# Will this change to a Trainium2 kernel pass its check?

The kernel runs 3 model parts in a row (retnet, t5enc, opt) on the 8 cores of one Trainium2 chip. It is written with Tile and Bass and kept as a source tree under src/, which a build step joins into one file. The check builds it, runs it in the instruction-level simulator with the race detector on, and compares the outputs with a reference. The source before the change passes.

## The change

~~~diff
--- a/src/common/memory.py
+++ b/src/common/memory.py
@@ -17,10 +17,11 @@
     "retnet.keep": (183392, 14368),
     "retnet.x_own": (197760, 3072),
     "retnet.early": (200832, 11328),
-    "retnet+t5enc.rows": (0, 24576, "landing start_low"),
+    "retnet+t5enc.rows": (24576, 24576, "landing start_high"),
     "retnet+t5enc.own": (197760, 3072, "x_own"),
-    "t5enc.xy": (0, 24576, "rows"),
-    "t5enc.main": (24576, 49152),
+    "t5enc.near": (0, 24576),
+    "t5enc.xy": (24576, 24576, "rows"),
+    "t5enc.far": (49152, 24576),
     "t5enc.w_gate": (98304, 20480),
     "t5enc.w_up": (118784, 20480),
     "t5enc.w_down": (139264, 20480),
--- a/src/retnet/config.py
+++ b/src/retnet/config.py
@@ -24,11 +24,11 @@
 qa2 qb2 qc2 M0 s1 fade1 qd2 pv1 ln1 rope2 gate1 qk3 T1 s2 fade2 f0 rope3
 v3 V3 pv2 ln2 gate2 m1 s3 fade3 g3 G3 M2 pv3 ln3 gate3
 qa4 qb4 qc4 M3 qd4 rope4 v4 V4 s4 fade4 g4 G4 pv4 ln4
-qk5 gate4 M4 rope5 O0 v5 V5 X0 O1 s5 fade5 g5 G5 X1
+qk5 gate4 M4 rope5 O0 L0 v5 V5 X0 O1 L1 s5 fade5 g5 G5 X1
 """
-ORDER_LAST_MIX = "pv5 ln5 o2 gate5 r2 T5"
+ORDER_LAST_MIX = "pv5 ln5 o2 L2 gate5 r2 T5"
 ORDER_FFN = "O3 X2 U0 X3 O4 H0 U1 X4 O5 t1 X5 h1"
-ORDER_DOWN = "U2 U3 H2 U4 H3 U5 H4 D0 H5 L0 R0 D1 R1 D2 R2 D3 R3 D4 R4 D5 R5"
+ORDER_DOWN = "U2 U3 H2 U4 H3 U5 H4 D0 H5 R0 D1 R1 D2 R2 D3 R3 D4 R4 D5 R5"
 def input_shard_spec():
     by_column = dict.fromkeys(("w_q", "w_k", "w_v", "w_g", "w_o", "w_up", "w_down"), (None, EVERY))
     return {**by_column, "g_m": (EVERY,), "log_decay": (EVERY,)}
--- a/src/retnet/layer.py
+++ b/src/retnet/layer.py
@@ -34,19 +34,21 @@
             self.sent_x = block.sent["x_t"]
             row_stats(self)
             fade_table(self)
-    def attention(self):
+    def attention(self, more):
         arrive = [t[:] for t in (*self.mr, *(self.x1r[b] for b in EARLY))]
+        steps = {**self.steps(), **more}
         with self.exchange.block(len(arrive), arrive, stream="mix") as self.mix_block:
-            run(ORDER_ATTN, self.steps())
-            run(ORDER_LAST_MIX, self.steps())
+            run(ORDER_ATTN, steps)
+            run(ORDER_LAST_MIX, steps)
     def feed_forward(self, more):
+        steps = {**self.steps(), **more}
         late = range(len(EARLY), NB)
         arrive = [t[:] for t in (*(self.x1r[b] for b in late), *self.hr)]
         with self.exchange.block(len(arrive) + 1, arrive, stream="ffn") as self.ffn_block:
             share_mix(self, NB - 1)
-            run(ORDER_FFN, self.steps())
+            run(ORDER_FFN, steps)
         with self.exchange.block(NB + 1, self.rows.blocks, stream="rows") as self.rows_block:
-            run(ORDER_DOWN, {**self.steps(), **more})
+            run(ORDER_DOWN, steps)
     def load_later(self, _):
         self.stream.start_all("retnet.", after=self.sent_x)
     def all_sent(self):
--- a/src/schedule.py
+++ b/src/schedule.py
@@ -8,7 +8,7 @@
 from src.t5enc.layer import T5Encoder
 BLOCKS = 6
 OPT_BLOCKS = 3
-UNDER_RETNET = (("g_a", "w_kqv"),)
+UNDER_RETNET = ("w_k",), ("w_q",), ("w_v", "g_a")
 UNDER_T5ENC = ("first_gb", "bias", "vrow", "own_gb"), ("k.0", "q.0", "v.0", "o.0")
 def run_all(tc, ins, outs):
     with ExitStack() as stack:
@@ -28,8 +28,9 @@
         with tc.manual_schedule():
             retnet.start()
             program.rank(tc.nc.vector)
-            retnet.attention()
-            retnet.feed_forward(ahead("t5enc", UNDER_RETNET, retnet))
+            under_retnet = ahead("t5enc", UNDER_RETNET, retnet)
+            retnet.attention(under_retnet)
+            retnet.feed_forward(under_retnet)
             program.rank(tc.nc.scalar)
             stream.start_all("t5enc.bias")
             t5enc.start()
--- a/src/t5enc/config.py
+++ b/src/t5enc/config.py
@@ -14,11 +14,12 @@
 N_WIDE = 3
 SSQ_GROUPS = ((0,), (1,), (2, 3), (4, 5))
 N_HID = 4
-WK_O, XT_O, WQ_O, WV_O = 0, 8192, 32768, 40960
-MIX_O = 0
-HID_O = (24576, 34816, 0, 10240)
-XYRAW_O = 45056
-MAIN = 49152
+NEAR, NEAR_OF = 8192, "kqv"
+FAR, XYRAW_O = 24576, 20480
+HID_AT = (
+    (("far", 0, 0, 5),), (("far", 10240, 0, 5),),
+    ((0, 0, 0, 3), (2, 0, 3, 5)), ((1, 0, 0, 3), (2, 4096, 3, 5)),
+)
 SN_O = 0
 PB_O = SN_O + N_SN * T * 4
 PT_O = 0
--- a/src/t5enc/ffn.py
+++ b/src/t5enc/ffn.py
@@ -3,10 +3,11 @@
 from src.common.section import Done
 from src.common.tensor import product
 from src.common.views import cut
-from src.t5enc.config import DC, HID_O, KT_D, NF, NT, N_HID, N_WIDE
+from src.t5enc.config import DC, HID_AT, KT_D, NF, NT, N_HID, N_WIDE
 from src.t5enc.wo import ffn_columns, ssq_group, xy_view
-def hid_view(L, i):
-    return cut(L.main, HID_O[i % N_HID], [8, NF * P])
+def hid_views(L, i):
+    tile = lambda which: L.far if which == "far" else L.near[which]
+    return [(j0, j1, cut(tile(which), at, [8, (j1 - j0) * P])) for which, at, j0, j1 in HID_AT[i % N_HID]]
 def hid_column(L, i, j):
     return L.hid[i % 3][:, j * P:(j + 1) * P]
 def gate_and_up(L, bank, i, j):
@@ -60,18 +61,21 @@
                 act.wait(nc.vector, j)
                 mul.step(gate(L, i, j - 1, L.gu[(j - 1) % 3], L.gl[(j - 1) % 3]))
 def send_hid(L, i):
-    L.block.gather(("hid", i), hid_view(L, i), L.hid[i % 3][:])
+    for j0, j1, view in hid_views(L, i):
+        L.block.gather(("hid", i), view, L.hid[i % 3][:, j0 * P:j1 * P])
     L.nc.gpsimd.nop()
-    L.hid_seen = L.block.arrive(("hid", i), [hid_view(L, i)])
+    L.hid_seen = L.block.arrive(("hid", i), [view for _, _, view in hid_views(L, i)])
     L.block.forget_own_send(("hid", i), L.hid_seen)
 def down(L, i):
-    nc, bank, hid = L.nc, L.bank(), hid_view(L, i)
+    nc, bank = L.nc, L.bank()
+    hid = {j: (view, j - j0) for j0, j1, view in hid_views(L, i) for j in range(j0, j1)}
     for m in range(2):
         pair = (L.xyraw[:, m, i * P:(i + 1) * P], L.consts.ident[:])
         product(nc, bank[:, m * P:(m + 1) * P], [pair], first=m == 0, last=False, side_by_side=True)
     for k in range(8 * NF):
         r, j = divmod(k, NF)
-        pair = (hid[:, r, j * P:(j + 1) * P], L.w_d[:, k, :])
+        view, at = hid[j]
+        pair = (view[:, r, at * P:(at + 1) * P], L.w_d[:, k, :])
         mm = product(nc, bank[:, 0:DC], [pair], first=False, last=k == 8 * NF - 1, side_by_side=True)
         L.block.forget_own_send(("hid", i), mm)
     L.made = [mm]
--- a/src/t5enc/layer.py
+++ b/src/t5enc/layer.py
@@ -3,7 +3,7 @@
 from src.common.program import Layer
 from src.common.section import Counter
 from src.t5enc.attn import attend, normalize, scores, softmax, transpose_mix, transpose_p
-from src.t5enc.config import ATTENTION, FEED_FORWARD, HAND_OVER, NF, NT, P, SSQ_GROUPS, START, XT_O
+from src.t5enc.config import ATTENTION, FEED_FORWARD, HAND_OVER, NF, NT, P, SSQ_GROUPS, START
 from src.t5enc.ffn import down, ffn_unit, ffn_up, send_hid, send_out, store_out
 from src.t5enc.loads import all_loads
 from src.t5enc.plan import place
@@ -34,8 +34,8 @@
         })
         late_constants(self)
     def run(self, more):
-        shared = [self.main[:, 0:XT_O // 2], *(landing[:] for landing in (*self.xy, *self.ssq))]
-        shared += [in_use(t) for t in (self.pass_a, self.pass_b)]
+        shared = [self.near[0][:], *(landing[:] for landing in (*self.xy, *self.ssq))]
+        shared += [self.far[:, 0:1], *(in_use(t) for t in (*self.near[1:], self.pass_a, self.pass_b))]
         with self.exchange.block(4 * NT + len(SSQ_GROUPS), shared) as self.block:
             self.bank = self.banks["attention"]
             run_order(ATTENTION, self.attention_steps())
--- a/src/t5enc/loads.py
+++ b/src/t5enc/loads.py
@@ -1,12 +1,13 @@
 from concourse import bass
 from src.common.names import P
 from src.common.stream import Load
-from src.t5enc.config import HEADS, NB, STRIP
+from src.t5enc.config import HEADS, NB, NEAR_OF, STRIP
 def all_loads(L):
     ins = L.ins
     loads = [Load("g_a", L.g_a, [(L.g_a[:], ins["g_a"][:].rearrange("(p j) -> p j", p=P))])]
     rows = lambda name: ins[name][:, :].rearrange("(p j) n -> p j n", p=P)
-    loads.append(Load("w_kqv", L.main, [(L.w_qkv["qkv".index(n)], rows(f"w_{n}")) for n in "kqv"]))
+    for tile, n in zip(L.near, NEAR_OF, strict=True):
+        loads.append(Load(f"w_{n}", tile, [(L.w_qkv["qkv".index(n)], rows(f"w_{n}"))]))
     for h in range(HEADS):
         loads.append(Load(f"bias{h}", L.bias[h], [(L.bias[h][:], bass.AP(ins["pos_bias"], h * NB, [[1, P], [1, STRIP]]))]))
     loads.append(Load("g_m", L.g_m, [(L.g_m[:], ins["g_m"][:].rearrange("(m p) -> p m", p=P))]))
--- a/src/t5enc/plan.py
+++ b/src/t5enc/plan.py
@@ -2,14 +2,14 @@
 from src.common.names import F32
 from src.common.views import cut
 from src.t5enc.config import (
-    DC, DH, FC, HEADS, JUNK_O, KT_D, MAIN, NF, NT, N_XY, P, SSQ_GROUPS, STRIP, T, WK_O, WQ_O, WV_O, XT_O, XYRAW_O,
+    DC, DH, FAR, FC, HEADS, JUNK_O, KT_D, NEAR, NEAR_OF, NF, NT, N_XY, P, SSQ_GROUPS, STRIP, T, XYRAW_O,
 )
 def place(L):
     a = L.arena
     L.xy = a.strip("t5enc.xy").tiles("xy", NT, [16 * P])
-    L.main = a.whole("t5enc.main", [MAIN // 2])
-    L.w_qkv = [cut(L.main, o, [KT_D, DC]) for o in (WQ_O, WK_O, WV_O)]
-    L.xt, L.xyraw = cut(L.main, XT_O, [KT_D, T]), cut(L.main, XYRAW_O, [2, T])
+    L.near, L.far = a.strip("t5enc.near").tiles("near", 3, [NEAR // 2]), a.whole("t5enc.far", [FAR // 2])
+    L.w_qkv = [cut(L.near[NEAR_OF.index(n)], 0, [KT_D, DC]) for n in "qkv"]
+    L.xt, L.xyraw = cut(L.far, 0, [KT_D, T]), cut(L.far, XYRAW_O, [2, T])
     L.junk = cut(L.pass_b, JUNK_O, [16 * P])
     L.w_g, L.w_u = (a.whole(f"t5enc.w_{n}", [KT_D, FC]) for n in ("gate", "up"))
     L.w_d, L.w_o = a.whole("t5enc.w_down", [8 * NF, DC]), a.whole("t5enc.w_o", [KT_D, DC])
--- a/src/t5enc/wo.py
+++ b/src/t5enc/wo.py
@@ -3,10 +3,10 @@
 from src.common.norm import fold, square
 from src.common.tensor import product, turn
 from src.common.views import cut
-from src.t5enc.config import KT_D, MIX_O, NT, N_XY, SSQ_GROUPS
+from src.t5enc.config import KT_D, NT, N_XY, SSQ_GROUPS
 from src.t5enc.start import row_broadcast, rows_of, rstd_of
 def mix_view(L, i):
-    return cut(L.main, MIX_O + 4096 * i, [8, 2 * P])
+    return cut(L.near[i // 2], i % 2 * 4096, [8, 2 * P])
 def xy_view(L, i):
     return L.xy[i][:].rearrange("p (r c) -> p r c", r=8)
 def ssq_group(i):
~~~

## Review

The diff moves retnet+t5enc.rows from offset 0 to 24576, t5enc.xy likewise, and splits t5enc.main into near at 0 and far at 49152. The hunk in memory.py shows part of a table with share names such as "landing start_high". Which regions of the first layer lie at 0 to 73728, and what do the third entries mean?

~~~text
$ cat -n src/common/memory.py | sed -n '1,80p'
1	SBUF = 212832
2	ALIGN = 32
3	MAP = {
4	    "consts.all": (212448, 384),
5	    "retnet.start_low": (0, 4096),
6	    "retnet.start_high": (24576, 24576),
7	    "retnet.landing": (0, 49152, "start_low start_high"),
8	    "retnet.w_o": (49152, 16384),
9	    "retnet.w_up": (65536, 16384),
10	    "retnet.attn": (81920, 20480),
11	    "retnet.proj": (102400, 56320),
12	    "retnet.tail": (81920, 24704, "attn proj"),
13	    "retnet.hidden": (109568, 49152, "proj"),
14	    "retnet.x_t": (158720, 24672),
15	    "retnet.w_down": (158720, 12288, "x_t"),
16	    "retnet.late_x1": (177152, 4096, "x_t"),
17	    "retnet.keep": (183392, 14368),
18	    "retnet.x_own": (197760, 3072),
19	    "retnet.early": (200832, 11328),
20	    "retnet+t5enc.rows": (0, 24576, "landing start_low"),
21	    "retnet+t5enc.own": (197760, 3072, "x_own"),
22	    "t5enc.xy": (0, 24576, "rows"),
23	    "t5enc.main": (24576, 49152),
24	    "t5enc.w_gate": (98304, 20480),
25	    "t5enc.w_up": (118784, 20480),
26	    "t5enc.w_down": (139264, 20480),
27	    "t5enc.w_o": (159744, 8192),
28	    "t5enc.small": (167936, 28672),
29	    "t5enc.bias": (200832, 11264),
30	    "t5enc.ffn": (200832, 11264, "bias"),
31	    "t5enc+opt.pass_a": (73728, 12288),
32	    "t5enc+opt.pass_b": (86016, 12288),
33	    "opt.region1": (0, 32768),
34	    "opt.low": (32768, 40960),
35	    "opt.mid": (86016, 12288, "pass_b"),
36	    "opt.region0": (98304, 32768),
37	    "opt.first_a": (131072, 8192),
38	    "opt.first_b": (159744, 4096),
39	    "opt.region2": (131072, 32768, "first_a first_b"),
40	    "opt.region3": (163840, 32768),
41	    "opt.first_stats": (196608, 1152),
42	    "opt.vectors": (197760, 3072),
43	    "opt.high": (200832, 11328),
44	}
45	BANKS = 8
46	BANK_MAP = {
47	    "retnet.all": (0, 8),
48	    "t5enc.low": (0, 4),
49	    "t5enc.start": (4, 4),
50	    "t5enc.scores": (4, 4, "start"),
51	    "t5enc.ffn": (4, 4, "start scores"),
52	    "opt.acc": (0, 5),
53	    "opt.s": (5, 2),
54	    "opt.t": (7, 1),
55	}
56	def check(plan, size, align):
57	    rows = [(*name.split("."), *row[:2], row[2].split() if len(row) > 2 else []) for name, row in plan.items()]
58	    for k, (layers, name, first, n, behind) in enumerate(rows):
59	        assert first % align == 0 and first + n <= size, f"{layers}.{name} does not fit"
60	        for others, other, start, m, _ in rows[:k]:
61	            together = set(layers.split("+")) & set(others.split("+"))
62	            assert not together or first >= start + m or start >= first + n or other in behind, f"{layers}.{name} lies on {other}"
63	check(MAP, SBUF, ALIGN)
64	check(BANK_MAP, BANKS, 1)
~~~

The table shows retnet.landing at 0 to 49152, retnet+t5enc.rows at 0 behind landing, and the checks compare regions of one layer alone (lines 60 to 62). The new t5enc.near at 0 therefore meets retnet.landing without a table check. Which tiles are placed in landing and rows, and where are mr, x1r and hr set and read?

~~~text
$ grep -rnE 'landing|\.mr\b|\.x1r\b|\.hr\b|start_low|start_high|\.rows\b|EARLY|rows_block|late_x1' src
src/retnet/stats.py:32:    nc.vector.reduce_sum(out=ss[:], in_=L.x1r[b][:, :, L.SUM:].bitcast(F32).rearrange("p c o -> p (c o)"), axis=AX.X)
src/retnet/config.py:9:EARLY = (0, 1)
src/retnet/layer.py:5:from src.retnet.config import EARLY, NB, NJ, ORDER_ATTN, ORDER_DOWN, ORDER_FFN, ORDER_LAST_MIX, P
src/retnet/layer.py:19:    rows_block: Block
src/retnet/layer.py:22:        self.rows, self.y = rows, own
src/retnet/layer.py:38:        arrive = [t[:] for t in (*self.mr, *(self.x1r[b] for b in EARLY))]
src/retnet/layer.py:43:        late = range(len(EARLY), NB)
src/retnet/layer.py:44:        arrive = [t[:] for t in (*(self.x1r[b] for b in late), *self.hr)]
src/retnet/layer.py:48:        with self.exchange.block(NB + 1, self.rows.blocks, stream="rows") as self.rows_block:
src/retnet/layer.py:54:        self.rows_block.has_read("sent", [self.y[:]])
src/retnet/attn.py:47:    L.mix_block.share(("mix", b), slots(L.mr[b][:]), rows(L.mixT[b][:]))
src/retnet/plan.py:3:from src.retnet.config import CW, DK, DV, EARLY, FIRST, GRANULES, H, LATER_W, NB, NE, NJ, T
src/retnet/plan.py:12:    s = a.strip("retnet.start_low")
src/retnet/plan.py:17:    s = a.strip("retnet.start_high")
src/retnet/plan.py:38:    L.x1_early = s.tiles("x1_", len(EARLY), [CW], F32)
src/retnet/plan.py:47:    L.x1r = s.tiles("x1r", len(EARLY), [CORES, NJ * P + 2], U16)
src/retnet/plan.py:52:    L.mr = a.strip("retnet.landing").tiles("mr", NB, [H, NE, P])
src/retnet/plan.py:57:    L.x1 = L.x1_early + a.strip("retnet.late_x1").tiles("x1_late", NB - len(EARLY), [CW], F32)
src/retnet/plan.py:58:    L.hr = a.strip("retnet.hidden").tiles("hr", NB, [CORES, NE, P])
src/retnet/plan.py:60:    L.x1r += s.tiles("x1r_late", NB - len(EARLY), [CORES, NJ * P + 2], U16)
src/retnet/ffn.py:8:from src.retnet.config import CW, DV, EARLY, H, NE, NJ
src/retnet/ffn.py:11:    product(L.nc, L.o_ps[b][:], [(L.mr[b][:, h, j, :], L.wo[:, h, j, :]) for h in range(H) for j in range(NE)])
src/retnet/ffn.py:22:    block = L.mix_block if b in EARLY else L.ffn_block
src/retnet/ffn.py:23:    block.share(("x1", b), L.x1r[b][:], L.x1s[b][:])
src/retnet/ffn.py:26:    x1 = lambda c, j: L.x1r[b][:, c, j * P:(j + 1) * P].bitcast(BF16)
src/retnet/ffn.py:34:    L.hid_seen = L.ffn_block.share(("hid", b), slots(L.hr[b][:]), rows(L.hidT[b][:]), sent="sent")
src/retnet/ffn.py:37:    pairs = [(L.hr[b][:, c, j, :], L.wdn[c // 2][:, c % 2, j, :]) for c in range(CORES) for j in range(NE)]
src/retnet/ffn.py:41:    L.rows.send(L.rows_block, ("rows", b), b, L.y[:, b, :], sent="sent")
src/retnet/ffn.py:42:    L.rows.arrive(L.rows_block, ("rows", b), b)
src/schedule.py:17:        rows_a = [t[:] for t in arena.strip("retnet+t5enc.rows").tiles("rows", BLOCKS, [D])]
src/common/memory.py:5:    "retnet.start_low": (0, 4096),
src/common/memory.py:6:    "retnet.start_high": (24576, 24576),
src/common/memory.py:7:    "retnet.landing": (0, 49152, "start_low start_high"),
src/common/memory.py:16:    "retnet.late_x1": (177152, 4096, "x_t"),
src/common/memory.py:20:    "retnet+t5enc.rows": (0, 24576, "landing start_low"),
src/opt/sums.py:54:        e = total(L, "d", layer, c, n, part, arrived[n], own, L.res[0][c], L.rows.in_place(c))
src/opt/sums.py:55:        sums.append(L.network.collect(f"out.{layer}.{c}.{n}", L.rows, c, half(n), [e]))
src/opt/sums.py:60:    emit = lambda: L.rows.store(c, half(n), (L.nc.sync, L.nc.scalar))
src/opt/layer.py:25:        self.rows = Rows(program, out, [rows(t[:]) for t in self.h], by_parity=True)
src/t5enc/layer.py:19:        self.x, self.xs, self.rows = x, own, rows
(48 lines in all)
~~~

The grep places mr in retnet.landing with NB tiles (src/retnet/plan.py line 52) and x1r, hr, x1 in other strips; the o_ps product reads mr (ffn.py line 11). Following the mr line of plan.py, what are the tile sizes, and which retnet tiles lie between 158720 and 200832, where t5enc.small with g_a may fall?

~~~text
$ cat -n src/retnet/plan.py | sed -n '1,68p'
1	from src.common.arena import Strip
2	from src.common.names import CORES, D, F32, P, U16
3	from src.retnet.config import CW, DK, DV, EARLY, FIRST, GRANULES, H, LATER_W, NB, NE, NJ, T
4	def place(L):
5	    a = L.arena
6	    L.bank = a.bank_ring("retnet.all")
7	    start(L, a)
8	    keep(L, a.strip("retnet.keep"))
9	    attention(L, a)
10	    feed_forward(L, a)
11	def start(L, a):
12	    s = a.strip("retnet.start_low")
13	    L.own = s.tile("own_rows", [2 * CW + 2], parts=1)
14	    L.ones = s.tile("ones", [P], parts=1)
15	    L.ga8 = s.tile("ga8", [CW], parts=CORES)
16	    L.xown = s.tile("xown", [LATER_W], U16)
17	    s = a.strip("retnet.start_high")
18	    L.xr = s.tile("xr", [len(FIRST), D])
19	    s.skip(4096)
20	    L.cs = [s.tile(n, [NB, P]) for n in ("cos_rows", "sin_rows")]
21	    L.gap = s.tile("gap", [T], F32)
22	    L.zero = s.tile("zero", [512])
23	    L.junk = s.tile("squares", [2 * CW])
24	    s = a.strip("retnet.proj")
25	    for name, n in (("wq", DK), ("wk", DK), ("wv", DV), ("wg", DV)):
26	        setattr(L, name, s.tile(name, [CORES, NJ, n]))
27	    L.turn = [s.tile(n, [NB, P]) for n in ("cosT", "sinT")]
28	    L.rope = [s.ring(f"rope{i}", [2, P], F32) for i in range(4)]
29	    s = a.strip("retnet.x_t")
30	    L.xT = [s.tile(f"xT{b}", [CORES, NJ, P]) for b in FIRST]
31	    L.xall = s.tile("xall", [CORES, LATER_W], U16)
32	def keep(L, s: Strip):
33	    L.small = {n: s.ring(n, [w], F32, bufs=2) for n, w in (
34	        ("bn", 6), ("mv", 2), ("ve", 1), ("negm", 1), ("rstd", 1), ("shift", 1), ("ss2", 1), ("mse2", 1), ("rs2", 1))}
35	    L.x1b_ring, L.x1_junk = s.ring("x1b", [CW], bufs=2), s.ring("x1_junk", [CW])
36	    L.mixT_ring, L.x1s_ring = s.ring("mixT", [NE, P], bufs=4), s.ring("x1s", [NJ * P + 2], U16, bufs=3)
37	    L.wdn3 = s.tile("wdn3", [2, NE, CW])
38	    L.x1_early = s.tiles("x1_", len(EARLY), [CW], F32)
39	    L.gaT = s.tile("gaT", [CORES, NJ], F32)
40	    L.cols = s.tile("own_cols", [2 * NJ + 1], F32)
41	    L.sums = s.tile("sums", [len(FIRST), GRANULES], F32)
42	    L.mse, L.rs, L.rv, L.leps, L.mse16 = (s.tile(n, [NB], F32) for n in ("mse", "rs", "rv", "leps", "mse16"))
43	    L.ss, L.ss_later = s.tile("ss", [len(FIRST)], F32), s.tile("ss_later", [NB - len(FIRST)], F32)
44	def attention(L, a):
45	    L.xs = a.whole("retnet.x_own", [NB, CW])
46	    s = a.strip("retnet.early")
47	    L.x1r = s.tiles("x1r", len(EARLY), [CORES, NJ * P + 2], U16)
48	    L.fade = s.tile("fade", [T], F32)
49	    s = a.strip("retnet.attn")
50	    L.qk, L.V = s.tiles("qk", NB, [2, 2, P]), s.tiles("V", NB, [DV])
51	    L.pT_ring, L.sg_ring, L.mixg_ring = s.ring("pT", [NB, P], bufs=2), s.ring("sg", [DV], bufs=3), s.ring("mixg", [DV], bufs=2)
52	    L.mr = a.strip("retnet.landing").tiles("mr", NB, [H, NE, P])
53	    L.wo = a.whole("retnet.w_o", [H, NE, CW])
54	def feed_forward(L, a):
55	    L.wup = a.whole("retnet.w_up", [CORES, NJ, DV])
56	    L.wdn = a.strip("retnet.w_down").tiles("wdn", 3, [2, NE, CW]) + [L.wdn3]
57	    L.x1 = L.x1_early + a.strip("retnet.late_x1").tiles("x1_late", NB - len(EARLY), [CW], F32)
58	    L.hr = a.strip("retnet.hidden").tiles("hr", NB, [CORES, NE, P])
59	    s = a.strip("retnet.tail")
60	    L.x1r += s.tiles("x1r_late", NB - len(EARLY), [CORES, NJ * P + 2], U16)
61	    L.hid_ring, L.hidT = s.ring("hid", [DV], bufs=2), s.tiles("hidT", NB, [NE, P])
~~~

The result of the earlier grep gave the place of mr but not the place of g_a, which the diff loads in the third group of UNDER_RETNET. The diff patches src/t5enc/plan.py, so that file decides it. Where does g_a lie, and what else lies there?

~~~text
$ cat -n src/t5enc/plan.py | sed -n '1,60p'
1	from src.common.arena import Strip, Turns
2	from src.common.names import F32
3	from src.common.views import cut
4	from src.t5enc.config import (
5	    DC, DH, FC, HEADS, JUNK_O, KT_D, MAIN, NF, NT, N_XY, P, SSQ_GROUPS, STRIP, T, WK_O, WQ_O, WV_O, XT_O, XYRAW_O,
6	)
7	def place(L):
8	    a = L.arena
9	    L.xy = a.strip("t5enc.xy").tiles("xy", NT, [16 * P])
10	    L.main = a.whole("t5enc.main", [MAIN // 2])
11	    L.w_qkv = [cut(L.main, o, [KT_D, DC]) for o in (WQ_O, WK_O, WV_O)]
12	    L.xt, L.xyraw = cut(L.main, XT_O, [KT_D, T]), cut(L.main, XYRAW_O, [2, T])
13	    L.junk = cut(L.pass_b, JUNK_O, [16 * P])
14	    L.w_g, L.w_u = (a.whole(f"t5enc.w_{n}", [KT_D, FC]) for n in ("gate", "up"))
15	    L.w_d, L.w_o = a.whole("t5enc.w_down", [8 * NF, DC]), a.whole("t5enc.w_o", [KT_D, DC])
16	    L.g_a, L.g_af = L.consts.spare.tile("g_a", [KT_D]), L.consts.spare.tile("g_af", [KT_D], F32)
17	    L.bias = a.strip("t5enc.bias").tiles("bias", HEADS, [STRIP])
18	    small(L, a.strip("t5enc.small"))
19	    feed_forward(L, a.strip("t5enc.ffn"))
20	    banks(L, a)
21	def small(L, s: Strip):
22	    t = s.tile
23	    L.qt, L.kt = t("qt", [2, T]), t("kt", [2, T])
24	    L.v = t("v", [NT, HEADS, DH + 1])
25	    L.rb = t("rb", [T], F32)
26	    L.xres = t("xres", [2, T])
27	    L.mixq, L.mixt = s.tiles("mixq", 2, [DC]), s.tiles("mixt", 2, [2 * P])
28	    L.xyp, L.sq = s.tiles("xyp", N_XY, [2 * P]), s.tiles("sq", N_XY, [2 * P])
29	    L.ssqcol = s.tiles("ssqcol", 2, [32])
30	    L.ssq = [t(f"ssq_in{n}", [8 * 32 * len(group)]) for n, group in enumerate(SSQ_GROUPS)]
31	    L.ssqrow = [t(f"ssqrow{n}", [32 * len(group)]) for n, group in enumerate(SSQ_GROUPS)]
32	    L.colf, L.rowf = t("colf", [32], F32), t("rowf", [32], F32)
33	    L.flip, L.g_m, L.ones = t("flip", [P]), t("g_m", [2]), t("ones", [1])
34	    L.ssx, L.rstd, L.split = t("ssx", [NT], F32), t("rstd", [NT], F32), t("split", [2 * NT])
35	    L.ssq2, L.rstd2, L.split2 = t("ssq2", [8 * NT], F32), t("rstd2", [NT], F32), t("split2", [2 * NT])
36	    L.nmax, L.rinv = t("nmax", [2 * 2 * NT], F32), t("rinv", [NT, HEADS], F32)
37	def feed_forward(L, s: Strip):
38	    L.gu, L.gl = s.tiles("gu", 3, [2 * P]), s.tiles("gl", 3, [P])
39	    L.rb2, L.hid = s.tiles("rb2_", 2, [P], F32), s.tiles("hid", 3, [NF * P])
40	    L.outp, L.sst = s.tiles("outp", 2, [DC]), s.tiles("sst", 2, [8 * 32])
41	def banks(L, a):
42	    low, start, ffn = (a.banks(f"t5enc.{stage}") for stage in ("low", "start", "ffn"))
43	    *L.pt_bank, L.o_bank, other = low
44	    L.s = a.banks("t5enc.scores", wide=2)
45	    L.banks = {
46	        "start": Turns([other, *start, *low[:3]]), "attention": Turns([other]),
47	        "hand_over": Turns([*ffn, other]), "ffn": Turns([*low, *ffn]),
48	    }
~~~

The plan puts g_a in consts.spare, away from t5enc.small, so g_a shares no bytes with a retnet strip; mr has NB tiles over retnet.landing. The diff loads w_k, w_q and w_v through Load of src/common/stream.py, as loads.py imports it. What does a started load wait for, on which queue, and how does a group's after argument act?

~~~text
$ cat -n src/common/stream.py | sed -n '1,70p'
1	from src.common.order import wait_for
2	RINGS = {"sync": 8, "scalar": 3, "gpsimd": 2}
3	SLOW = 3
4	class Load:
5	    def __init__(self, name, tile, parts, queue="sync"):
6	        self.name, self.tile, self.parts, self.queue = name, tile, parts, queue
7	        self.count = 16 * len(parts)
8	    def issue(self, nc, sem):
9	        for out, in_ in self.parts:
10	            getattr(nc, self.queue).dma_start(out=out, in_=in_() if callable(in_) else in_).then_inc(sem, 16)
11	class Stream:
12	    def __init__(self, tc):
13	        self.tc, self.nc = tc, tc.nc
14	        self.sems = {q: [tc.alloc_semaphore(f"{q}_load{i}") for i in range(n)] for q, n in RINGS.items()}
15	        self.turn = dict.fromkeys(RINGS, 0)
16	        self.offered = {}
17	        self.slow = []
18	    def offer(self, layer, loads):
19	        for one in loads:
20	            self.offered[f"{layer}.{one.name}"] = one
21	    def next_sem(self, queue):
22	        self.turn[queue] += 1
23	        return self.sems[queue][(self.turn[queue] - 1) % RINGS[queue]]
24	    def start(self, name, after=(), slow=False):
25	        one = self.offered.pop(name)
26	        sem = self.next_sem(one.queue)
27	        with self.tc.tile_critical(name=name, done={(sem, one.count): [one.tile[:]]}) as section:
28	            one.issue(self.nc, sem)
29	        started = Started(section)
30	        if slow:
31	            after = [*after, *self.slow[-SLOW:][:len(self.slow) >= SLOW]]
32	            self.slow.append(started)
33	        wait_for(self.tc, started, after, "leave the DMA engines to others")
34	        return started
35	    def start_all(self, prefix, after=()):
36	        return [self.start(name, after) for name in [*self.offered] if name.startswith(prefix)]
37	    def check(self):
38	        assert not self.offered, f"never loaded: {[*self.offered]}"
39	class Started:
40	    def __init__(self, section):
41	        self.ins = section
42	class Section:
43	    def __init__(self, stream, done):
44	        self.stream, self.done = stream, done
45	        self.count = {}
46	        self.landed = {}
47	    def start(self, name):
48	        one = self.stream.offered.pop(name)
49	        sem = self.stream.next_sem(one.queue)
50	        before = self.count.get(sem, 0)
51	        if before:
52	            getattr(self.stream.nc, one.queue).wait_ge(sem, before)
53	        one.issue(self.stream.nc, sem)
54	        self.count[sem] = before + one.count
55	        self.landed[name.split(".", 1)[1]] = sem, self.count[sem]
56	    def wait(self, engine, name):
57	        engine.wait_ge(*self.landed[name])
58	    def finish(self):
59	        for sem, count in self.count.items():
60	            self.done.setdefault((sem, count), [])
~~~

The plan puts g_a in consts.spare and mr in retnet.landing, but shows no order for loads. The diff builds under_retnet by ahead in src/schedule.py before retnet.attention. How does ahead build the L steps, and which layers take the rows?

~~~text
$ cat -n src/schedule.py | sed -n '1,60p'
1	from contextlib import ExitStack
2	from src.common.handover import Rows
3	from src.common.names import D, OWN
4	from src.common.program import Program
5	from src.opt.layer import Opt
6	from src.opt.start import standard_rows
7	from src.retnet.layer import Retnet
8	from src.t5enc.layer import T5Encoder
9	BLOCKS = 6
10	OPT_BLOCKS = 3
11	UNDER_RETNET = (("g_a", "w_kqv"),)
12	UNDER_T5ENC = ("first_gb", "bias", "vrow", "own_gb"), ("k.0", "q.0", "v.0", "o.0")
13	def run_all(tc, ins, outs):
14	    with ExitStack() as stack:
15	        program = Program(tc, ins, stack.enter_context)
16	        arena, stream = program.arena, program.stream
17	        rows_a = [t[:] for t in arena.strip("retnet+t5enc.rows").tiles("rows", BLOCKS, [D])]
18	        own_a = arena.whole("retnet+t5enc.own", [BLOCKS, OWN])
19	        passed = [arena.whole(f"t5enc+opt.pass_{half}", [BLOCKS // 2 * D]) for half in "ab"]
20	        rows_b = [tile[:, i * D:(i + 1) * D] for tile in passed for i in range(BLOCKS // 2)]
21	        to_t5enc = Rows(program, outs[0], rows_a, wide=BLOCKS)
22	        to_opt = Rows(program, outs[1], rows_b, wide=OPT_BLOCKS)
23	        retnet = Retnet(program, outs[0], to_t5enc, own_a)
24	        t5enc = T5Encoder(program, outs[1], rows_a, own_a, to_opt, passed)
25	        opt = Opt(program, outs[2], rows_b[:OPT_BLOCKS], passed[0])
26	        def ahead(layer, groups, under):
27	            return {"L": lambda n: [stream.start_all(f"{layer}.{name}", under.made) for name in groups[n]]}
28	        with tc.manual_schedule():
29	            retnet.start()
30	            program.rank(tc.nc.vector)
31	            retnet.attention()
32	            retnet.feed_forward(ahead("t5enc", UNDER_RETNET, retnet))
33	            program.rank(tc.nc.scalar)
34	            stream.start_all("t5enc.bias")
35	            t5enc.start()
36	            retnet.all_sent()
37	            for i in range(BLOCKS):
38	                to_t5enc.store(i)
39	            stream.start_all("t5enc.")
40	            t5enc.run({**ahead("opt", UNDER_T5ENC, t5enc), "Z": lambda c: standard_rows(opt, c)})
41	            opt.run()
42	        stream.check()
43	        program.exchange.check()
~~~

Stream.start issues one section per load, for these loads with done on one semaphore of the sync queue's ring of 8, and waits for what it gets as after, here under.made, which ahead hands in. Hazards now open: mr bytes under near, made at L0, two gathers under one hid key, hid 2 and 3 over unread mix landings, block entry on near and far. Which lines set made, gather, arrive and in_use?

~~~text
$ grep -rnE '\.made\b|def (gather|arrive|in_use|forget_own_send|share|block|has_read|run|run_order|whole|strip|tiles|tile|wait_for|load_later|steps|project|send|forget\w*)\(|^class |"o":|"O":' src
src/retnet/proj.py:8:def tiles(L, b):
src/retnet/startup.py:24:class Startup:
src/retnet/layer.py:15:class Retnet(Layer):
src/retnet/layer.py:50:    def load_later(self, _):
src/retnet/layer.py:55:    def steps(self):
src/retnet/ffn.py:38:    L.made = [product(L.nc, ps[:], pairs)]
src/retnet/loads.py:37:    def whole(name, tile, rows, n, j):
src/schedule.py:27:            return {"L": lambda n: [stream.start_all(f"{layer}.{name}", under.made) for name in groups[n]]}
src/common/handover.py:3:class Rows:
src/common/handover.py:11:    def send(self, block, key, i, src, sent=None):
src/common/handover.py:14:    def arrive(self, block, key, i, hold=False):
src/common/section.py:2:class Counter:
src/common/section.py:16:class Done(dict):
src/common/section.py:19:class Rooms:
src/common/arena.py:8:class Ring:
src/common/arena.py:14:class Turns:
src/common/arena.py:20:class Strip:
src/common/arena.py:29:    def tile(self, name, dims, dtype=BF16, parts=P):
src/common/arena.py:33:    def tiles(self, name, n, dims, dtype=BF16):
src/common/arena.py:38:class Arena:
src/common/arena.py:42:    def strip(self, region):
src/common/arena.py:44:    def whole(self, region, dims, dtype=BF16):
src/common/peers.py:9:class Peers:
src/common/peers.py:29:    def send(self, transfers, tracked=False, local=None, instead=None):
src/common/stream.py:4:class Load:
src/common/stream.py:11:class Stream:
src/common/stream.py:39:class Started:
src/common/stream.py:42:class Section:
src/common/order.py:3:def run(script, steps):
src/common/order.py:14:def wait_for(tc, inst, others, reason):
src/common/constants.py:13:class Constants:
src/common/exchange.py:10:def in_use(tile):
src/common/exchange.py:12:class Exchange:
src/common/exchange.py:16:    def block(self, keys, shared, stream=None, ring=False, local=0):
src/common/exchange.py:24:class Block(Peers):
src/common/exchange.py:29:    def gather(self, key, dst, src, pattern=TO_ALL, sent=None, local=False):
src/common/exchange.py:36:    def arrive(self, key, aps, hold=False):
src/common/exchange.py:38:    def share(self, key, dst, src, sent=None):
src/common/exchange.py:41:    def has_read(self, sent, sources):
src/common/exchange.py:43:    def forget_own_send(self, key, inst):
(59 lines in all)
~~~

That result printed a part of its 59 lines: retnet/ffn.py line 38 sets made in the down product, and Block and in_use stand in common/exchange.py. ahead reads under.made, now at L0 in ORDER_ATTN. Where else is made set or given a default, and in which order does t5enc run its mix, xy and hid steps?

~~~text
$ grep -rnE '\bmade\b|[A-Za-z]+[0-9]( [A-Za-z]+[0-9])+|^(ATTENTION|FEED_FORWARD|HAND_OVER)|in_use\(|load_later|send_hid|mix_view\(|xy_view\(' src
src/retnet/config.py:17:x0.0 x0.1 w1 g0.0 g0.1 v0.0 v0.1 x0.2 g1.0 g1.1 g0.2 v0.2 g1.2 v1.0 v1.1 x1.0 v1.2 x1.1
src/retnet/config.py:20:g6.0 own g6.1 g6.2 t3 v6.0 t4 v6.1 t5 v6.2 g7.0 r0 g7.1 g7.2 v7.0 r1 v7.1 v7.2
src/retnet/config.py:23:W0 V0 G0 V1 G1 V2 G2 rope0 qa1 qb1 s0 fade0 qc1 pv0 ln0 qd1 rope1 gate0
src/retnet/config.py:24:qa2 qb2 qc2 M0 s1 fade1 qd2 pv1 ln1 rope2 gate1 qk3 T1 s2 fade2 f0 rope3
src/retnet/config.py:25:v3 V3 pv2 ln2 gate2 m1 s3 fade3 g3 G3 M2 pv3 ln3 gate3
src/retnet/config.py:26:qa4 qb4 qc4 M3 qd4 rope4 v4 V4 s4 fade4 g4 G4 pv4 ln4
src/retnet/config.py:27:qk5 gate4 M4 rope5 O0 v5 V5 X0 O1 s5 fade5 g5 G5 X1
src/retnet/config.py:29:ORDER_LAST_MIX = "pv5 ln5 o2 gate5 r2 T5"
src/retnet/config.py:30:ORDER_FFN = "O3 X2 U0 X3 O4 H0 U1 X4 O5 t1 X5 h1"
src/retnet/config.py:31:ORDER_DOWN = "U2 U3 H2 U4 H3 U5 H4 D0 H5 L0 R0 D1 R1 D2 R2 D3 R3 D4 R4 D5 R5"
src/retnet/layer.py:50:    def load_later(self, _):
src/retnet/layer.py:60:            "W": self.load_later,
src/retnet/ffn.py:38:    L.made = [product(L.nc, ps[:], pairs)]
src/retnet/loads.py:5:ON_SP = "xa g0 v0 xb g1 v1 x1 g2 v2 g3 v3 x2 g4 v4 g5 v5 x3 g6 v6 g7 v7 cos sin q0 k0 q1 k1"
src/schedule.py:27:            return {"L": lambda n: [stream.start_all(f"{layer}.{name}", under.made) for name in groups[n]]}
src/common/exchange.py:10:def in_use(tile):
src/common/program.py:23:        self.made = []
src/opt/layer.py:101:        shared = [t[:] for t in (*self.h, *self.m, *self.mix, *self.stats)] + [in_use(self.passed)]
src/t5enc/config.py:27:    T0 U0 T1 U1 K0 T2 R0 K1 E0 R1 U2 E1 T3 K2 R2 E2 U3 T4 K3 R3 U4 E3 T5 K4 R4 K5 E4 U5
src/t5enc/config.py:28:    R5 E5 Q0 V0
src/t5enc/config.py:30:ATTENTION = """
src/t5enc/config.py:31:    S0 Q2 S1 Q1 P0 V5 S2 V1 P1 V4 S3 V3 P2 S4 V2 P3 S5 A0 Q3 A1 N0 P4 M0 A2 P5 S6 Q4 S7 A3 N1
src/t5enc/config.py:32:    Q5 P6 M1 S8 A4 Y0 P7 A5 S9 N2 O0 P8 A6 X0 S10 H1 A7 M2 N3 P9 S11 O1
src/t5enc/config.py:34:HAND_OVER = """
src/t5enc/config.py:35:    A8 M3 A9 N4 P10 Y3 P11 X1 M4 A10 A11 F0.0 N5 O2 O3 M5
src/t5enc/config.py:37:FEED_FORWARD = """
src/t5enc/config.py:38:    F0.1 X2 F0.2 F0.3 X3 O4 O5 X4 F0.4 X5 L0 G1 G2 D0 G3 D1 W0 G4 W1 G5 D2 L1 W2 Z0 D3 Z1 D4 W3 Z2 D5 W4 W5
src/t5enc/layer.py:7:from src.t5enc.ffn import down, ffn_unit, ffn_up, send_hid, send_out, store_out
src/t5enc/layer.py:38:        shared += [in_use(t) for t in (self.pass_a, self.pass_b)]
src/t5enc/layer.py:50:            self.block.gather(("mix", i), mix_view(self, i), self.mixt[i % 2][:])
src/t5enc/layer.py:54:            self.block.arrive(("mix", i), [mix_view(self, i)], hold)
src/t5enc/layer.py:79:                send_hid(self, i)
src/t5enc/layer.py:87:                self.block.arrive(("xy", NT - 1), [xy_view(self, NT - 1)], hold=True)
src/t5enc/layer.py:88:            send_hid(self, i)
src/t5enc/ffn.py:13:    xy = xy_view(L, i)
src/t5enc/ffn.py:62:def send_hid(L, i):
src/t5enc/ffn.py:77:    L.made = [mm]
src/t5enc/wo.py:8:def mix_view(L, i):
src/t5enc/wo.py:10:def xy_view(L, i):
src/t5enc/wo.py:23:    nc, bank, mix = L.nc, L.bank(), mix_view(L, i)
(41 lines in all)
~~~

The earlier listing pointed to src/common/exchange.py, lines 10 to 43, for in_use, block, gather, arrive and forget_own_send; the diff gathers two views under one key for hid 2 and 3. How are arrivals counted per key, and what does a block do with the shared tiles?

~~~text
$ cat -n src/common/exchange.py | sed -n '1,60p'
1	from contextlib import contextmanager
2	from src.common.names import GROUPS
3	from src.common.order import drop_waits
4	from src.common.peers import Peers
5	RING = 50
6	TO_ALL = "R p f -> S p R f"
7	def slots(ap):
8	    names = " ".join("abcdef"[:len(ap.shape) - 2])
9	    return ap if len(ap.shape) == 3 else ap.rearrange(f"p r {names} -> p r ({names})")
10	def in_use(tile):
11	    return tile[:, tile.shape[1] - 1:]
12	class Exchange:
13	    def __init__(self, tc):
14	        self.tc, self.blocks = tc, []
15	    @contextmanager
16	    def block(self, keys, shared, stream=None, ring=False, local=0):
17	        n = RING if ring else keys + local
18	        with self.tc.collective(replica_groups=GROUPS, sems=n, shared_outs=shared, stream=stream) as cc:
19	            self.blocks.append(Block(self.tc, cc, cc.sems[n - keys:], cc.sems[:local]))
20	            yield self.blocks[-1]
21	    def check(self):
22	        for block in self.blocks:
23	            assert not block.owed, f"nothing waits for {[*block.owed]}"
24	class Block(Peers):
25	    def __init__(self, tc, cc, free, local):
26	        super().__init__(tc, cc, free, local)
27	        self.owed = {}
28	        self.sent = {}
29	    def gather(self, key, dst, src, pattern=TO_ALL, sent=None, local=False):
30	        counter = self.slot(sent) if sent else self.next_local(self.broadcast_inc) if local else None
31	        inc = self.cc.remote_dma_broadcast_einops(dst, src, remote_sem=self.slot(key), repeat=pattern, local_sem=counter)
32	        self.owed[key] = self.owed.get(key, 0) + inc
33	        self.sent.setdefault(key, []).append(self.cc.last_trigger)
34	        if sent:
35	            self.owed[sent] = self.owed.get(sent, 0) + self.broadcast_inc
36	    def arrive(self, key, aps, hold=False):
37	        return self.cc.wait_inc(self.slot(key), self.owed.pop(key), acquire=aps, block_collective=hold)
38	    def share(self, key, dst, src, sent=None):
39	        self.gather(key, dst, src, sent=sent)
40	        return self.arrive(key, [dst])
41	    def has_read(self, sent, sources):
42	        self.cc.wait_inc(self.slot(sent), self.owed.pop(sent), acquire_for_writing=sources, block_collective=True)
43	    def forget_own_send(self, key, inst):
44	        drop_waits(self.tc, inst, self.sent[key], "the arrivals cover this core's own block")
~~~

Owed adds up per key, so the two gathers of hid 2 or of hid 3 reach one wait; made defaults to [] in program.py line 23, so L0 finds it. X5 stands before G1 in FEED_FORWARD. Open: mix_block holds mr in shared_outs while L0 loads over it, and Q1 to Q5 read near[1] after entry. What do collective, shared_outs and wait_inc do?

~~~text
$ grep -rnE 'shared_outs|block_collective|acquire_for_writing|def collective|def wait_inc' lib/concourse
(library or docs, not printed)
~~~

The listing did not explain the behaviour. What must order a later writer or reader of a collective's shared outputs?

~~~text
$ cat -n lib/concourse/tile.py | sed -n '590,669p'
(library or docs, not printed)
~~~

lib/concourse/tile.py says that the readiness of data is declared by acquire= or acquire_for_writing= of wait_inc, and that the collective's token does not imply it. Open: with made empty at L0, no manual wait orders the load of near[0] behind O0; and forget_own_send now hands two sends to drop_waits for hid 2 and 3, imported from common/order.py. How does Arena allocate overlapping regions, and what does drop_waits call?

~~~text
$ grep -rnE 'reason|\bothers\b|alloc|pool|drop|MAP|script|assert .*(wait|edge|dep)|self\.(at|first|end|tc)\b.*(tile|tensor|sbuf)' src/common
src/common/section.py:4:        self.sem = tc.alloc_semaphore(name)
src/common/arena.py:3:from src.common.memory import ALIGN, BANK_MAP, BANKS, MAP
src/common/arena.py:9:    def __init__(self, pool, tag, at, bufs, dims=None, dtype=BF16):
src/common/arena.py:10:        self.pool, self.tag, self.at, self.bufs, self.dims, self.dtype = pool, tag, at, bufs, dims, dtype
src/common/arena.py:13:        return self.pool.tile([P, *dims], dtype or self.dtype, name=self.tag, tag=self.tag, bufs=self.bufs, offset=self.at)
src/common/arena.py:21:    def __init__(self, pool, region):
src/common/arena.py:22:        self.pool, self.region = pool, region
src/common/arena.py:23:        self.at, size = MAP[region][:2]
src/common/arena.py:32:        return self.pool.tile([parts, *dims], dtype, name=name, tag=name, bufs=1, offset=at)
src/common/arena.py:37:        return Ring(self.pool, f"{self.region.split('.')[0]}_{name}", at, bufs, dims, dtype)
src/common/arena.py:40:        self.sbuf = enter(tc.sbuf_pool(name="arena", bufs=1))
src/common/arena.py:41:        self.psum = enter(tc.psum_pool(name="banks", bufs=1))
src/common/arena.py:47:        first, n = BANK_MAP[region][:2]
src/common/arena.py:54:        first, n = BANK_MAP[region][:2]
src/common/peers.py:57:        others = range(1, CORES)
src/common/peers.py:58:        arrived = lambda: self.arrived(key, [mask(x) for x in others], [dst[:, x] for x in others])
src/common/stream.py:14:        self.sems = {q: [tc.alloc_semaphore(f"{q}_load{i}") for i in range(n)] for q, n in RINGS.items()}
src/common/stream.py:27:        with self.tc.tile_critical(name=name, done={(sem, one.count): [one.tile[:]]}) as section:
src/common/stream.py:33:        wait_for(self.tc, started, after, "leave the DMA engines to others")
src/common/order.py:3:def run(script, steps):
src/common/order.py:4:    for word in script.split():
src/common/order.py:14:def wait_for(tc, inst, others, reason):
src/common/order.py:15:    for other in others:
src/common/order.py:16:        tc.add_manual_dep(inst.ins, other.ins.name, SYNC, reason=reason)
src/common/order.py:17:def drop_waits(tc, inst, others, reason):
src/common/order.py:18:    for other in others:
src/common/order.py:19:        tc.declare_no_dep(inst.ins, other.ins, query=mybir.DependencyQuery.ANY_SYNC, reason=reason)
src/common/memory.py:3:MAP = {
src/common/memory.py:46:BANK_MAP = {
src/common/memory.py:60:        for others, other, start, m, _ in rows[:k]:
src/common/memory.py:61:            together = set(layers.split("+")) & set(others.split("+"))
src/common/memory.py:63:check(MAP, SBUF, ALIGN)
src/common/memory.py:64:check(BANK_MAP, BANKS, 1)
src/common/exchange.py:3:from src.common.order import drop_waits
src/common/exchange.py:23:            assert not block.owed, f"nothing waits for {[*block.owed]}"
src/common/exchange.py:44:        drop_waits(self.tc, inst, self.sent[key], "the arrivals cover this core's own block")
~~~

The grep showed that Arena places its tiles by offset in one SBUF pool, and that drop_waits only calls declare_no_dep per send; neither line shows how the pool orders overlapping tiles or whether an absent edge is refused. Those points, and which G step holds xy 5, stay open. Does the changed kernel pass the check with the loads moved behind O0, O1 and o2?

## Verdict

1. The change loads w_k, w_q and w_v at L0, L1 and L2, into near at 0, 8192 and 16384; rows and xy move to 24576, and far takes 49152.
2. Old L0 followed H5 and D0, with made as a manual wait. Now made is [] (program.py:23) at all three, so order rests on Tile's tracking.
3. Main risk: landing's 49152 bytes hold six mr tiles (memory.py:7, plan.py:52), 8192 each, so near[0], near[1], near[2] match mr0, mr1, mr2. ffn.py:11 reads mr[b]; the orders put O0 before L0, O1 before L1, o2 before L2. Tile likely makes each load wait for that product. How the pool orders overlaps was not read: open, weighed low.
4. rows over mr3 to mr5: O3, O4 and O5 stand before rows_block; its shared outputs likely hold the ready signal for them.
5. Two gathers each for hid 2 and 3, one for the others: owed adds both (exchange.py:32), one arrive pops it; sends are listed. A missing edge in declare_no_dep stays open, likely harmless.
6. Mix 2 and 3 over w_q: Q5 stands before M2 and M3; old mix 2 lay over xt under that order. The hold at H1 is likely, but was not read.
7. Hid 2 and 3 now cover mix 4 and 5: O5 and X5 stand before G2 and G3, and t5enc/layer.py:87 holds xy 5; which step it serves was not read, so this is open.
8. Outcome: likely passes.

Forecast: passes.

## The check

~~~text
tile_stack_retnet_t5enc_opt.py: 49 modules, 2368 lines
Relative error of output 0 in the simulator: 4.518e-03
Relative error of output 1 in the simulator: 6.407e-03
Relative error of output 2 in the simulator: 8.039e-03
1 passed
~~~

## What the pass rests on

The changed kernel passes, so the overlap of near with mr held. Its safety rests likely on Tile's tracking of the tiles on these bytes, since made is [] at L0. Arena gives the pool explicit offsets. What do the pages say of tiles at an offset that overlap a live tile: a wait for release, or a refusal?

~~~text
$ grep -rnE 'offset=|[Oo]verlap.*tile|tile.*overlap|manual_schedule' docs
(library or docs, not printed)
~~~

The listing pointed to docs/trainium-docs/programming-models/02-tile.md lines 48 to 65: tiles at offsets may overlap, and a first write gets waits from Tile; the cut lines did not show for which accesses. The early load of w_k must meet that rule. What happens to a tile on the same bytes that is still read after the first write of a later tile?

~~~text
$ cat -n docs/trainium-docs/programming-models/02-tile.md | sed -n '46,74p'
(library or docs, not printed)
~~~

Line 48 of 02-tile.md says of tiles placed with offset= that the first write of one waits for the last use of those written earlier on its bytes, so L0, which stands behind M0 and O0, waits for O0 through the tiles. What matters then is whether a tile first written between the loads and the last use of the near tiles, which also take the mix and hid landings, lies on their bytes. Does the kernel still build when rows lies at 0 again?

Moving rows to 24576 keeps near at 0 to 24576 free of any tile that must be written after the weights have landed and read before their last use. With rows at 0 again, w_k is loaded into near[0] at L0, then rows_block must write rows on those bytes. That first write waits for the last use of near[0], while the t5enc steps that use near[0] need the rows first. Tile's scheduler should refuse the kernel as a deadlock over tile slots, before any core runs.

~~~diff
--- a/src/common/memory.py
+++ b/src/common/memory.py
@@ -17,9 +17,9 @@
     "retnet.keep": (183392, 14368),
     "retnet.x_own": (197760, 3072),
     "retnet.early": (200832, 11328),
-    "retnet+t5enc.rows": (24576, 24576, "landing start_high"),
+    "retnet+t5enc.rows": (0, 24576, "landing start_low"),
     "retnet+t5enc.own": (197760, 3072, "x_own"),
-    "t5enc.near": (0, 24576),
+    "t5enc.near": (0, 24576, "rows"),
     "t5enc.xy": (24576, 24576, "rows"),
     "t5enc.far": (49152, 24576),
     "t5enc.w_gate": (98304, 20480),
~~~

A deadlock at the build is likely: the scheduler should report that a rows tile waits for its slot, held by a near tile whose last use needs the rows, and the simulator should not start.

~~~text
tile_stack_retnet_t5enc_opt.py: 49 modules, 2368 lines
E   concourse.bass_interp.DeadlockException: Deadlock detected!
E   Tile retnet_t5enc_rows0_102 (needed by I-2037, InstRemoteDMABroadcastHostgenTriggerAnt from src/common/exchange.py:18) is waiting for a slot of tag 'retnet_t5enc_rows0' (without tag= or offset=, a tile's tag is its name) of pool 'arena' (bufs=1); live tiles on the bytes of that tag's free slots: t5enc_near0_197.
E   Tile retnet_t5enc_rows1_103 (needed by I-2037, InstRemoteDMABroadcastHostgenTriggerAnt from src/common/exchange.py:18) is waiting for a slot of tag 'retnet_t5enc_rows1' (without tag= or offset=, a tile's tag is its name) of pool 'arena' (bufs=1); live tiles on the bytes of that tag's free slots: t5enc_near0_197.
E   Tile retnet_t5enc_rows2_104 (needed by I-2037, InstRemoteDMABroadcastHostgenTriggerAnt from src/common/exchange.py:18) is waiting for a slot of tag 'retnet_t5enc_rows2' (without tag= or offset=, a tile's tag is its name) of pool 'arena' (bufs=1); live tiles on the bytes of that tag's free slots: t5enc_near1_198.
E   Tile retnet_t5enc_rows3_105 (needed by I-2037, InstRemoteDMABroadcastHostgenTriggerAnt from src/common/exchange.py:18) is waiting for a slot of tag 'retnet_t5enc_rows3' (without tag= or offset=, a tile's tag is its name) of pool 'arena' (bufs=1); live tiles on the bytes of that tag's free slots: t5enc_near1_198.
E   Tile retnet_t5enc_rows4_106 (needed by I-2037, InstRemoteDMABroadcastHostgenTriggerAnt from src/common/exchange.py:18) is waiting for a slot of tag 'retnet_t5enc_rows4' (without tag= or offset=, a tile's tag is its name) of pool 'arena' (bufs=1); live tiles on the bytes of that tag's free slots: t5enc_near2_199.
E   Tile retnet_t5enc_rows5_107 (needed by I-2037, InstRemoteDMABroadcastHostgenTriggerAnt from src/common/exchange.py:18) is waiting for a slot of tag 'retnet_t5enc_rows5' (without tag= or offset=, a tile's tag is its name) of pool 'arena' (bufs=1); live tiles on the bytes of that tag's free slots: t5enc_near2_199.
E   If tiles on the same bytes must be live at the same time, give one of them other bytes, for example with offset= or a larger ring window.
Core 0 deadlocked waiting for tile slot retnet_t5enc_rows0_102 (space=SB, bytes=524288, tag=Some("retnet_t5enc_rows0_arena_95")) in I-2037
Core 0 deadlocked waiting for tile slot retnet_t5enc_rows1_103 (space=SB, bytes=524288, tag=Some("retnet_t5enc_rows1_arena_95")) in I-2037
Core 0 deadlocked waiting for tile slot retnet_t5enc_rows2_104 (space=SB, bytes=524288, tag=Some("retnet_t5enc_rows2_arena_95")) in I-2037
Core 0 deadlocked waiting for tile slot retnet_t5enc_rows3_105 (space=SB, bytes=524288, tag=Some("retnet_t5enc_rows3_arena_95")) in I-2037
Core 0 deadlocked waiting for tile slot retnet_t5enc_rows4_106 (space=SB, bytes=524288, tag=Some("retnet_t5enc_rows4_arena_95")) in I-2037
Core 0 deadlocked waiting for tile slot retnet_t5enc_rows5_107 (space=SB, bytes=524288, tag=Some("retnet_t5enc_rows5_arena_95")) in I-2037
(cores stuck: [0]; every core's waits and its program are in check.log)
1 failed
~~~

## Why

In src/common/memory.py the change moves rows from 0 to 24576 and puts near at 0, where L0 to L2 load w_k, w_q and w_v before rows_block; mix_view still uses near in t5enc.run(), after rows_block. By 02-tile.md, tiles placed with offset= may overlap, and Tile holds back the first write of one until every tile written before it there has been used for the last time. With rows back at 0 the build deadlocked: rows0 to rows5 waited for slots on bytes where near0 to near2 were live. The runs do not isolate the places of L0 to L2 behind O0, O1 and o2, nor the mix and hid landings. Here and in the source before the change, the kernel passed where rows and the weights loaded by the L steps had separate bytes, and failed where they shared them.

Read before the verdict: src/common/memory.py:1-80, src/retnet/plan.py:1-68, src/t5enc/plan.py:1-60, src/common/stream.py:1-70, src/schedule.py:1-60, src/common/exchange.py:1-60, lib/concourse/tile.py:590-669.
